# Will this change to a Trainium2 kernel pass its check?

The kernel runs 3 model parts in a row (tinyllama, hgrn, minicpm2) on the 8 cores of one Trainium2 chip. It is written with Tile and Bass and kept as a source tree under src/, which a build step joins into one file. The check builds it, runs it in the instruction-level simulator with the race detector on, and compares the outputs with a reference. The source before the change passes.

## The change

~~~diff
--- a/src/schedule.py
+++ b/src/schedule.py
@@ -135,6 +135,7 @@
     m_ffn.ffn_in(cx, m)
     m_ffn.ffn_out(cx, m)
     cx.exchange.finish()
+    cx.nc.sync.wait_ge(cx.pe.sem, 9999)
 def finished(cx, done, h, m):
     for x, mark in [(h.p.y0all[i], h.y0all[i]) for i in range(3)] + [(h.p.y1all[i], h.y1all[i]) for i in range(3)] + [(m.p.y2all, m.y2all)]:
         cx.arena.retire([x], [mark])
~~~

## Review

The change adds one line after cx.exchange.finish() in src/schedule.py: a wait on cx.nc.sync for cx.pe.sem to reach 9999. What stands around line 138 of that file, and which phases come before and after the new wait?

~~~text
$ cat -n src/schedule.py | sed -n '85,145p'
85	    run(ins[2])
86	    run(outs[0], outs[1])
87	    step(y0s[0])
88	    weave(outs[2], y0s[0])
89	    step(y0s[1])
90	    h.glu_done = t.glu_done
91	    h.trail_free = [t.down[2]]
92	    h_gates.join_columns(cx, h)
93	    gates, h_x1s, h_ins = ([f(cx, h, i) for i in three] for f in (h_gates.gates, h_output.finish, h_in.ffn_in))
94	    part = cx.exchange.ends("part")
95	    weave(gates[0], y0s[1])
96	    step(y0s[2])
97	    weave(gates[1], y0s[2])
98	    h.msg_free = cx.exchange.ends("y0")
99	    h.flow_free = [t.y0[2]]
100	    run(h_output.output(cx, h, 0, 0, *part))
101	    run(h_output.output(cx, h, 1, 1, *part))
102	    run(gates[2])
103	    step(h_x1s[0])
104	    weave(h_output.output(cx, h, 2, 0, *cx.exchange.ends("s0")), h_x1s[0])
105	    step(h_x1s[1])
106	    weave(h_ins[0], h_x1s[1])
107	    step(h_x1s[2])
108	    weave(h_out.ffn_out(cx, h, 0, 1, *cx.exchange.ends("s1")), h_x1s[2])
109	    run(h_ins[1])
110	    run(h_out.ffn_out(cx, h, 1, 0, *cx.exchange.ends("s2")))
111	    h_out.finish(cx, h, 0)
112	    run(h_ins[2])
113	    h_out.send_rows(cx, h, 0)
114	    cx.arena.retire([*t.p.mixed, *t.p.x1all, t.p.wide_junk, *h.p.y0T, *h.p.x1all], cx.progress())
115	    run(h_out.ffn_out(cx, h, 2, 1, *cx.exchange.ends("half0")))
116	    m.hidden_free = cx.pe.now()
117	    cx.stream.free("wd2", m.hidden_free)
118	    keys = m_cache.turn_keys(cx, m)
119	    for _ in range(5):
120	        step(keys)
121	    h_out.finish(cx, h, 1)
122	    h_out.finish(cx, h, 2)
123	    m.y1 = h.y1[2]
124	    m.early_free = [h.x1[2]]
125	    m_entry.entry(cx, m)
126	    m.seen["x"] = m.xall
127	    m_project.clear_queries(cx, m)
128	    run(keys)
129	    h_out.send_rows(cx, h, 1)
130	    h_out.send_rows(cx, h, 2)
131	    m_project.project(cx, m)
132	    m_scores.scores(cx, m)
133	    m_values.values(cx, m)
134	    m_output.output(cx, m)
135	    m_ffn.ffn_in(cx, m)
136	    m_ffn.ffn_out(cx, m)
137	    cx.exchange.finish()
138	def finished(cx, done, h, m):
139	    for x, mark in [(h.p.y0all[i], h.y0all[i]) for i in range(3)] + [(h.p.y1all[i], h.y1all[i]) for i in range(3)] + [(m.p.y2all, m.y2all)]:
140	        cx.arena.retire([x], [mark])
141	    for x in [*cx.arena.placed, *(b.tensor for b in cx.arena.banks)]:
142	        for mark in cx.arena.retired.get(x.name, cx.progress()):
143	            done.setdefault((mark.sem, mark.value), []).append(x[:])
144	def stores(cx, h, m):
145	    nc, outs = cx.nc, cx.outs
~~~

Lines 125 to 137 show the new wait stands at the end of the schedule after m_ffn.ffn_out and cx.exchange.finish(), ahead of finished and stores. Does anything else in src/ use wait_ge, nc.sync or the sem of the pe?

~~~text
$ grep -rnE 'wait_ge|\.sync\b|pe\.sem|\.sem\b' src
src/schedule.py:143:            done.setdefault((mark.sem, mark.value), []).append(x[:])
src/schedule.py:149:            nc.sync.dma_start(out=y0[:, 0:NEXT_D].rearrange("t (c n) -> t c n", c=8), in_=h.p.y0all[i][:, :, 0:NEXT])
src/schedule.py:150:            nc.sync.dma_start(out=y0[:, NEXT_D:].rearrange("t (c n) -> t c n", c=8), in_=h.p.y0all[i][:, :, NEXT:])
src/schedule.py:152:            nc.sync.dma_start(out=outs[1][128 * i : 128 * i + 128, :], in_=h.p.y1all[i][:].rearrange("p c n -> p (c n)"))
src/schedule.py:153:        nc.sync.dma_start(out=outs[2][:, :], in_=m.p.y2all[:].rearrange("p c n -> p (c n)"))
src/common/stream.py:44:                cx.hold(nc.sync, x.mark())
src/common/stream.py:55:                cx.hold(nc.sync, Mark(self.sems[k], self.counts[k]))
src/common/stream.py:57:                cx.hold(nc.sync, *y.freed)
src/common/stream.py:59:                source = source(nc.sync) if callable(source) else source
src/common/stream.py:60:                nc.sync.dma_start(out=part(x.tile), in_=source).then_inc(self.sems[k], 16)
src/common/order.py:5:        self.sem, self.count = tc.alloc_semaphore(name), 0
src/common/order.py:7:        inst.then_inc(self.sem, 1)
src/common/order.py:9:        return Mark(self.sem, self.count)
src/common/order.py:11:        return Mark(self.sem, self.count) if self.count else None
src/common/order.py:17:            if m is None or self.passed.get((engine.engine, m.sem.name), 0) >= m.value:
src/common/order.py:19:            engine.wait_ge(m.sem, m.value)
src/common/order.py:20:            self.passed[engine.engine, m.sem.name] = m.value
src/tinyllama/weights.py:46:        cx.nc.sync.dma_start(out=p.cs[:, :, j, :], in_=ins[n].rearrange("(i p) e -> p i e", p=128)).then_inc(sem, 16)
~~~

Lines 138 to 145 show finished and stores follow the function that the new line closes. What does stores do, and what of it runs on nc.sync after the new wait?

~~~text
$ cat -n src/schedule.py | sed -n '138,200p'
138	def finished(cx, done, h, m):
139	    for x, mark in [(h.p.y0all[i], h.y0all[i]) for i in range(3)] + [(h.p.y1all[i], h.y1all[i]) for i in range(3)] + [(m.p.y2all, m.y2all)]:
140	        cx.arena.retire([x], [mark])
141	    for x in [*cx.arena.placed, *(b.tensor for b in cx.arena.banks)]:
142	        for mark in cx.arena.retired.get(x.name, cx.progress()):
143	            done.setdefault((mark.sem, mark.value), []).append(x[:])
144	def stores(cx, h, m):
145	    nc, outs = cx.nc, cx.outs
146	    with cx.tc.manual_schedule(engines={EngineType.SP}):
147	        for i in range(3):
148	            y0 = outs[0][128 * i : 128 * i + 128, :]
149	            nc.sync.dma_start(out=y0[:, 0:NEXT_D].rearrange("t (c n) -> t c n", c=8), in_=h.p.y0all[i][:, :, 0:NEXT])
150	            nc.sync.dma_start(out=y0[:, NEXT_D:].rearrange("t (c n) -> t c n", c=8), in_=h.p.y0all[i][:, :, NEXT:])
151	        for i in range(3):
152	            nc.sync.dma_start(out=outs[1][128 * i : 128 * i + 128, :], in_=h.p.y1all[i][:].rearrange("p c n -> p (c n)"))
153	        nc.sync.dma_start(out=outs[2][:, :], in_=m.p.y2all[:].rearrange("p c n -> p (c n)"))
~~~

Lines 144 to 153 show that stores issues output DMAs on nc.sync, and line 19 of src/common/order.py is the one wait_ge in src/. How does order.py count the semaphore, and by what step does it increment?

~~~text
$ cat -n src/common/order.py | sed -n '1,60p'
1	from collections import namedtuple
2	Mark = namedtuple("Mark", "sem value")
3	class Progress:
4	    def __init__(self, tc, name):
5	        self.sem, self.count = tc.alloc_semaphore(name), 0
6	    def tick(self, inst):
7	        inst.then_inc(self.sem, 1)
8	        self.count += 1
9	        return Mark(self.sem, self.count)
10	    def now(self):
11	        return Mark(self.sem, self.count) if self.count else None
12	class Holds:
13	    def __init__(self):
14	        self.passed = {}
15	    def __call__(self, engine, *marks):
16	        for m in marks:
17	            if m is None or self.passed.get((engine.engine, m.sem.name), 0) >= m.value:
18	                continue
19	            engine.wait_ge(m.sem, m.value)
20	            self.passed[engine.engine, m.sem.name] = m.value
21	def run(*stages):
22	    for s in stages:
23	        for _ in s:
24	            pass
25	def step(*stages):
26	    for s in stages:
27	        next(s, None)
28	def pause(gaps):
29	    for _ in range(gaps):
30	        yield
31	def weave(main, *others):
32	    left = list(others)
33	    for _ in main:
34	        while left:
35	            if next(left[0], left) is left:
36	                left.pop(0)
37	                continue
38	            break
39	    run(*left)
~~~

Lines 5 to 11 of order.py show one increment of 1 per tick and a count that rises with it, with no clear in that class. Which lines of src/ contain cx.pe.tick, as a complete list, and so which sites raise the awaited semaphore?

~~~text
$ grep -rnE 'pe\.tick' src
src/minicpm2/output.py:10:    m = cx.pe.tick(chain(cx, bank.f[0:N, 0:OWN], [(x[:, k // GROUPS, N * (k % GROUPS) : N * (k % GROUPS) + N], w[:, k, :]) for k in range(8 * GROUPS)], {0: [*free, here, s.mixall]}))
src/minicpm2/values.py:27:    m = cx.pe.tick(inst)
src/minicpm2/project.py:17:    m = cx.pe.tick(chain(cx, bank.f[0:N, 0:QKV], [(t, w[:, k, :]) for k, t in enumerate(operand(x))], {0: [*free, here, s.xall], 8: [joined]}))
src/minicpm2/ffn.py:17:        m = cx.pe.tick(chain(cx, bank.f[0:N, 0:FF], [(t, w[:, k, FF * h : FF * h + FF]) for k, t in enumerate(operand(x))], {0: [*free, here, s.x1all], 8: [joined]}))
src/minicpm2/ffn.py:33:    m = cx.pe.tick(chain(cx, bank.f[0:N, 0:OWN], [(p.hall[:, k // FF_BLOCKS, N * (k % FF_BLOCKS) : N * (k % FF_BLOCKS) + N], w[:, k, :]) for k in range(8 * FF_BLOCKS)], {0: [*free, here, s.hall]}))
src/minicpm2/scores.py:21:        m = cx.pe.tick(inst)
src/minicpm2/entry.py:11:    m = cx.pe.tick(nc.tensor.matmul(cols.f[0:HALF, N : 2 * N], y[:, 128:OWN], pick, start=True, stop=True))
src/minicpm2/entry.py:12:    r = cx.pe.tick(nc.tensor.matmul(rows.f[0:N, 0:OWN], pick, y[:], start=True, stop=True))
src/common/norm.py:23:    m = cx.pe.tick(nc.tensor.matmul(bank.f[:, 0:128], scale.to_broadcast([128, 128]), cx.consts.eye32[:], start=True, stop=True))
src/common/reduce.py:15:        m = cx.pe.tick(inst)
src/common/reduce.py:33:    return bank, cx.pe.tick(inst)
src/common/vectors.py:25:        m = cx.pe.tick(inst)
src/common/pipes.py:7:    cx.arena.wide.give(bank, cx.pe.tick(inst))
src/common/pipes.py:23:    return bank, cx.pe.tick(inst)
src/tinyllama/project.py:13:        m = cx.pe.tick(chain(cx, bank.f[:, lo : lo + width], [(hT[:, k, :], w[:, k, :]) for k in range(16)], waits))
src/tinyllama/ffn_in.py:30:        marks[b] = cx.pe.tick(chain(cx, bank.f[:, T * at : T * at + T], [(block(k), x_tiles[k]) for k in range(16)], {0: waits}))
src/tinyllama/attend.py:34:    m = cx.pe.tick(nc.tensor.matmul(bank.f[:, n - T : n], q, k[:, n - T : n], start=False, stop=True))
src/tinyllama/attend.py:44:    s.p_read[h] = m = cx.pe.tick(inst)
src/tinyllama/attend.py:55:    s.pT_read[h] = m = cx.pe.tick(inst)
src/hgrn/gates.py:28:        marks.append(cx.pe.tick(inst))
src/hgrn/ffn_in.py:18:        m = cx.pe.tick(inst)
~~~

The list shows 21 lines holding the pe.tick text. The lines so far do not show which block encloses the schedule body or who calls it. What does the caller set up in the head of src/schedule.py, and is cx.pe made there?

~~~text
$ cat -n src/schedule.py | sed -n '1,80p'
1	from collections import defaultdict
2	from types import SimpleNamespace
3	from concourse.mybir import EngineType
4	from src.common.consts import Consts
5	from src.common.context import Context
6	from src.common.order import pause, run, step, weave
7	from src.common.pipes import warm
8	from src.common.stream import Gate, Stream
9	from src.common.vectors import Vectors, own_rows
10	from src.hgrn import ffn_in as h_in, ffn_out as h_out, gates as h_gates, output as h_output, plan as h_plan, weights as h_weights
11	from src.minicpm2 import cache as m_cache, entry as m_entry, ffn as m_ffn, output as m_output, plan as m_plan, project as m_project, scores as m_scores, values as m_values, weights as m_weights
12	from src.tinyllama.config import NEXT, NEXT_D
13	from src.tinyllama import attend as t_attend, entry as t_entry, ffn_in as t_in, ffn_out as t_out, output as t_output, plan as t_plan, project as t_project, weights as t_weights
14	def build(tc, ins, outs):
15	    cx = Context(tc, ins, outs)
16	    with cx.stack:
17	        t, h, m = states(cx)
18	        done = {}
19	        with tc.tile_critical(name="layers", done=done):
20	            body(cx, t, h, m)
21	            finished(cx, done, h, m)
22	        stores(cx, h, m)
23	def states(cx):
24	    t, h, m = SimpleNamespace(), SimpleNamespace(), SimpleNamespace()
25	    ti, hi, mi = cx.inputs("tinyllama"), cx.inputs("hgrn"), cx.inputs("minicpm2")
26	    cx.consts = Consts(cx)
27	    names, pieces = own_rows(h_weights.vectors(hi) + m_weights.vectors(mi))
28	    t.vectors = h.vectors = m.vectors = Vectors(cx, "late", names, pieces, cx.nc.gpsimd)
29	    t.own = Vectors(cx, "own_g", ["g", "g+"], t_weights.own_pieces(cx, ti), cx.nc.gpsimd)
30	    t.gains = Vectors(cx, "gains", range(16), t_weights.gain_pieces(ti), cx.nc.scalar, step=4)
31	    gate = lambda d, i: Gate(lambda: d.get(i))
32	    tl, hl, ml = t_weights.loads(cx, ti), h_weights.loads(hi), m_weights.loads(mi)
33	    t.x1all, t.y0T, h.mixed, h.x1all, h.parts, m.seen = {}, {}, {}, {}, {}, {}
34	    rotary = lambda: t_weights.rotary(cx, t.p)
35	    cx.stream = Stream(cx, [*tl[:6], rotary, *tl[6:-1], gate(t.x1all, 1), tl[-1], *hl[:-1], gate(h.mixed, 1), hl[-1], gate(h.x1all, 2), *ml[:3], gate(m.seen, "x"), *ml[3:]])
36	    t.p = t_plan.plan(cx)
37	    h.p = h_plan.plan(cx, t.p)
38	    m.p = m_plan.plan(cx, h.p)
39	    for s, names in ((t, "r hT projected turned v qkT p_read pT_read attended mixT mixed x1 x1_turned hid parts down y0 y0all"), (h, "s x1 x1_turned hid y1 y1all")):
40	        for n in names.split():
41	            setattr(s, n, {})
42	    t.glu_done, t.next = None, h.p
43	    h.y0all, h.y0T, h.y0, h.trailed, h.done, h.gate_free = t.y0all, t.y0T, t.y0, [None, None], [None, None], [None, None]
44	    m.keys = {}
45	    return t, h, m
46	def body(cx, t, h, m):
47	    three = range(3)
48	    t.vectors.clear()
49	    cx.stream.advance()
50	    cx.consts.identity()
51	    t.gains.load()
52	    cx.consts.masks()
53	    cx.exchange.open()
54	    t.gains.turn()
55	    for i in three:
56	        t_entry.entry(cx, t, i)
57	    t_weights.shape_rotary(cx, t.p)
58	    projects, attends, outputs, x1s, ins, outs, y0s = ([f(cx, t, i) for i in three] for f in (t_project.project, t_attend.attend, t_output.output, t_output.finish, t_in.ffn_in, t_out.ffn_out, t_out.finish))
59	    t.own.load()
60	    t_weights.own_columns(cx, t.p)
61	    t.vectors.load(t.vectors.cleared)
62	    h_weights.bias(cx, h.p)
63	    m_weights.rotary(cx, m.p)
64	    warm(cx, 8, t.p.hT[0][:, 0:4, :].rearrange("p k t -> p (k t)"), *t.hT[0])
65	    step(*projects[:2])
66	    run(projects[0])
67	    step(projects[2])
68	    run(projects[1])
69	    weave(attends[0], projects[2])
70	    step(attends[1], attends[1])
71	    run(outputs[0], attends[1])
72	    t.vectors.turn()
73	    t.own.turn()
74	    step(attends[2], attends[2])
75	    run(outputs[1])
76	    step(x1s[0])
77	    weave(attends[2], x1s[0])
78	    run(outputs[2])
79	    step(x1s[1])
80	    t_in.join_columns(cx, t)
~~~

Lines 19 to 22 of src/schedule.py show the body inside tile_critical with the done table, and Context made at line 15. Where does src/common/context.py set the engine counters, the semaphores, and the exchange?

~~~text
$ grep -rnE . src/common/context.py
1:from contextlib import ExitStack
2:from src.common.arena import Arena
3:from src.common.exchange import Exchange
4:from src.common.order import Holds, Progress
5:class Context:
6:    def __init__(self, tc, ins, outs):
7:        self.tc, self.nc, self.ins, self.outs = tc, tc.nc, ins, outs
8:        self.stack = ExitStack()
9:        self.arena = Arena(tc.nc, self.stack)
10:        self.hold = Holds()
11:        self.pe, self.act, self.dve, self.pool = (Progress(tc, n) for n in ("pe", "act", "dve", "pool"))
12:        self.exchange = Exchange(self)
13:        self.pids = {}
14:        self.stream = self.consts = self.squared = None
15:    def pid(self, engine):
16:        if engine.engine not in self.pids:
17:            self.pids[engine.engine] = engine.partition_id()
18:        return self.pids[engine.engine]
19:    def progress(self):
20:        return [c.now() for c in (self.pe, self.act, self.dve, self.pool)]
21:    def hold_pool(self, *marks):
22:        self.hold(self.nc.gpsimd, self.pool.now(), *marks)
23:    def inputs(self, layer):
24:        return {k[len(layer) + 1 :]: v for k, v in self.ins.items() if k.startswith(layer + "_")}
~~~

Line 11 of context.py makes cx.pe a Progress on a semaphore named pe, a separate one from act, dve and pool. The tick list names src/common/pipes.py lines 7 and 23 among the sites that raise the pe semaphore. How many increments does each use of warm and of chain in src/common/pipes.py add, one per instruction or one per chain?

~~~text
$ cat -n src/common/pipes.py | sed -n '1,40p'
1	from src.common.types import ACT
2	def warm(cx, count, rhs, *after):
3	    bank, free = cx.arena.wide.take()
4	    cx.hold(cx.nc.tensor, *free, *after)
5	    for _ in range(count):
6	        inst = cx.nc.tensor.matmul(bank.f[:, 0 : rhs.shape[-1]], cx.consts.eye[:], rhs, start=True, stop=True)
7	    cx.arena.wide.give(bank, cx.pe.tick(inst))
8	def chain(cx, out, pairs, waits=None):
9	    pe, last = cx.nc.tensor, len(pairs) - 1
10	    for k, (lhsT, rhs) in enumerate(pairs):
11	        if waits and k in waits:
12	            cx.hold(pe, *waits[k])
13	        inst = pe.matmul(out, lhsT, rhs, start=k == 0, stop=k == last)
14	    return inst
15	def turn(cx, blocks, *after):
16	    pe, bank = cx.nc.tensor, cx.arena.small.take()
17	    bank, free = bank
18	    cx.hold(pe, *free, cx.consts.ready, *after)
19	    for out, in_ in blocks:
20	        k = in_.shape[0]
21	        lo = in_.base_partition()
22	        inst = pe.transpose(out(bank.h), in_, cx.consts.eye[lo : lo + k, lo : lo + k])
23	    return bank, cx.pe.tick(inst)
24	def turn_out(cx, x, width, out, gains, *after):
25	    nc, n = cx.nc, x.shape[0]
26	    widths = [min(128, width - 128 * b) for b in range(-(-width // 128))]
27	    bank, mark = turn(cx, [(lambda h, b=b, w=w: h[0:w, n * b : n * b + n], x[:, 128 * b : 128 * b + w]) for b, w in enumerate(widths)], *after)
28	    cx.hold(nc.scalar, mark)
29	    for b, w in enumerate(widths):
30	        inst = nc.scalar.activation(out[0:w, n * b : n * b + n], bank.h[0:w, n * b : n * b + n], ACT.Copy, scale=gains[0:w, b : b + 1])
31	        end = cx.act.tick(inst)
32	    cx.arena.small.give(bank, end)
33	    return end
~~~

pipes.py lines 7 and 23 tick once per warm or turn, after the loop of matmuls or transposes. The list of ticks names the sites but not the loops around them. Which for statements stand in src/tinyllama, one of the folders with pe.tick sites?

~~~text
$ grep -rnE '^ *(for .* in .*:|[A-Z_, ]+ = .*)$' src/tinyllama
src/tinyllama/config.py:1:TOKENS, TILES, T = 384, 3, 128
src/tinyllama/config.py:2:D, OWN, NEXT, REST = 2048, 256, 192, 64
src/tinyllama/config.py:3:NEXT_D = 8 * NEXT
src/tinyllama/config.py:4:HEADS, E = 4, 64
src/tinyllama/config.py:5:QUERY, KEYS = HEADS * E, E
src/tinyllama/config.py:6:QKV = QUERY + 2 * KEYS
src/tinyllama/config.py:7:FF, WHOLE, HALF = 704, 5, 64
src/tinyllama/config.py:8:STEP = 4
src/tinyllama/config.py:9:SCORE_SCALE = 0.125
src/tinyllama/project.py:10:    for n, width in (("w_q", QUERY), ("w_k", KEYS), ("w_v", KEYS)):
src/tinyllama/weights.py:24:    for c in range(8):
src/tinyllama/weights.py:25:        for h, row in enumerate((NEXT * c + 128, NEXT_D + REST * c)):
src/tinyllama/weights.py:45:    for j, n in enumerate(("cos", "sin")):
src/tinyllama/weights.py:51:    for h in range(2):
src/tinyllama/ffn_in.py:7:    for j, n in enumerate(("w_gate", "w_up")):
src/tinyllama/ffn_in.py:26:    for b in range(2 * WHOLE + 1):
src/tinyllama/ffn_in.py:41:        for load in ("w_gate", "w_up", "gu_half"):
src/tinyllama/attend.py:10:    for h in range(HEADS + 3):
src/tinyllama/attend.py:42:    for j in range(i + 1):
src/tinyllama/attend.py:53:    for j in range(i + 1):
src/tinyllama/entry.py:9:    for half in range(2):
~~~

The tinyllama for statements printed run over ranges of up to 11. Which lines of src/ raise or clear any semaphore by another way, so that pe could be touched outside a tick?

~~~text
$ grep -rnE 'then_inc|sem_inc|sem_clear|sem_dec|_sem\b|dma_reset' src
src/minicpm2/weights.py:25:        nc.gpsimd.dma_start(out=p.cs[:, j, :], in_=ins[n].rearrange("o e -> (o e)").partition_broadcast(N)).then_inc(sem, 16)
src/common/stream.py:60:                nc.sync.dma_start(out=part(x.tile), in_=source).then_inc(self.sems[k], 16)
src/common/order.py:7:        inst.then_inc(self.sem, 1)
src/common/consts.py:16:        nc.scalar.dma_start(out=dst[:], in_=src[:, :]).then_inc(sem, 16)
src/common/vectors.py:17:            self.engine.dma_start(out=dst, in_=src if isinstance(rows, slice) else src.unsqueeze(0)).then_inc(sem, 16)
src/common/exchange.py:15:        pool.remote_dma_broadcast_einops(every.bitcast(I32), mine.bitcast(I32), remote_sem=arrived, local_sem=done, **pattern)
src/common/exchange.py:16:        end = Mark(done, pool.remote_dma_broadcast_local_sem_inc)
src/tinyllama/weights.py:40:    pool.dma_start(out=p.xown[:, :, 0:NEXT], in_=x[:, :, bass.ds(pid * NEXT, NEXT)]).then_inc(sem, 16)
src/tinyllama/weights.py:41:    pool.dma_start(out=p.xown[:, :, NEXT:OWN], in_=x[:, :, bass.ds(pid * REST + NEXT_D, REST)]).then_inc(sem, 16)
src/tinyllama/weights.py:46:        cx.nc.sync.dma_start(out=p.cs[:, :, j, :], in_=ins[n].rearrange("(i p) e -> p i e", p=128)).then_inc(sem, 16)
src/hgrn/weights.py:20:    cx.nc.gpsimd.dma_start(out=p.b_o[:], in_=cx.inputs("hgrn")["b_o"][:].partition_broadcast(128)).then_inc(sem, 16)
~~~

One line, order.py line 7, raises the pe semaphore; the other then_inc lines add 16 to sem names of DMA, and no clear was listed. The src/tinyllama for statements are known now. What loops stand in src/minicpm2, with their bounds, around the ticks of output, values, project, ffn, scores and entry?

~~~text
$ grep -rnE '^ *(for .* in .*:|while .*:|[A-Z_, ]+ = .*)$' src/minicpm2
src/minicpm2/config.py:1:N, FIRST = 24, 104
src/minicpm2/config.py:2:D, OWN, HALF = 1536, 192, 64
src/minicpm2/config.py:3:K_TILES = 12
src/minicpm2/config.py:4:E, GROUPS, PAIRS, BLOCKS, PAST = 64, 3, 12, 5, 640
src/minicpm2/config.py:5:ROWS = N * GROUPS
src/minicpm2/config.py:6:QKV = (GROUPS + 2) * E
src/minicpm2/config.py:7:FF, FF_BLOCKS, FF_ROWS = 480, 4, 120
src/minicpm2/config.py:8:SCORE_SCALE, RESIDUAL_SCALE = 0.125, 0.194
src/minicpm2/values.py:20:    for c in range(2):
src/minicpm2/values.py:23:    for b in range(N):
src/minicpm2/values.py:25:        for j in range(BLOCKS):
src/minicpm2/values.py:30:    for c in range(2):
src/minicpm2/project.py:26:    for c in range(2):
src/minicpm2/weights.py:9:    for n, lo, w in (("w_q", 0, OWN), ("w_k", OWN, E), ("w_v", OWN + E, E)):
src/minicpm2/weights.py:24:    for j, n in enumerate(("cos", "sin")):
src/minicpm2/weights.py:30:    for h in range(2):
src/minicpm2/ffn.py:15:    for h in range(2):
src/minicpm2/ffn.py:22:    for b in banks:
src/minicpm2/cache.py:9:    for i in range(PAIRS):
src/minicpm2/scores.py:5:PARTS = ((0, 512), (512, PAST + 1 - 512))
src/minicpm2/scores.py:12:    for part, (lo, width) in enumerate(PARTS):
src/minicpm2/scores.py:16:        for i in range(PAIRS):
src/minicpm2/scores.py:19:            for i in range(PAIRS):
src/minicpm2/scores.py:29:    for part, (lo, width) in enumerate(PARTS):
src/minicpm2/entry.py:13:    for x in p.xm:
~~~

The exact pe total was not printed, but the two sites in pipes.py tick once per warm or turn. Does the check stop with SP blocked on pe at 9999?

## Verdict

1. The change appends to body, inside tile_critical of src/schedule.py line 19, a wait of nc.sync until cx.pe.sem reaches 9999. No tile, bank or offset moves, so memory sharing is unchanged.
2. Before, the SP stream went from the holds and loads in src/common/stream.py lines 44 to 60 to the output DMAs in stores, schedule.py lines 149 to 153. Holds.__call__ waits for marks; those of Progress come from counted ticks.
3. Who can raise pe: context.py line 11 gives it its own semaphore, and order.py line 7 adds 1 per tick. The greps over src/ for pe.tick (21 lines) and for increments and clears show no other raise by name and no sem_clear.
4. How high: pipes.py lines 7 and 23 tick after their inner loops. The attend loop has 4 heads; ffn_in of tinyllama has 11 passes; other loops printed are short. The exact total was not summed, but nothing read approaches 9999.
5. Premature passing: the added wait is not needed by any reader and cannot let an access go early, so races are not opened.
6. Build: a refusal of this wait stays open.
7. Outcome: SP likely blocks for ever, the stores behind it never issue, and the run ends in deadlock.

Forecast: deadlock.

## The check

~~~text
tile_stack_tinyllama_hgrn_minicpm2.py: 44 modules, 1442 lines
E   concourse.bass_interp.DeadlockException: Deadlock detected!
Core 6 deadlocked waiting for Sem101 (pe), sem=240 is_ge 9999 in I-3926
Core 6 deadlocked waiting for Sem97 (barrier_Pool_Activation_PE_DVE_SP_release), sem=0 is_ge 1 in I-3968
Core 6 deadlocked waiting for Sem97 (barrier_Pool_Activation_PE_DVE_SP_release), sem=0 is_ge 1 in I-3970
Core 6 deadlocked waiting for Sem97 (barrier_Pool_Activation_PE_DVE_SP_release), sem=0 is_ge 1 in I-3972
Core 6 deadlocked waiting for Sem96 (barrier_Pool_Activation_PE_DVE_SP_gather), sem=3 is_ge 4 in I-3976
(cores stuck: [0, 1, 2, 3, 4, 5, 6, 7]; every core's waits and its program are in check.log)
1 failed
~~~

## Finding the cause

The check stopped in the simulator: pe stands at 240 and I-3926 waits for 9999, on core 6, with all eight cores stuck. Which lines of check.log tell whether the other cores wait on pe with the same count?

~~~text
$ grep -rnE 'I-3926|\(pe\)' check.log
17: Core 6 deadlocked waiting for Sem101 (pe), sem=240 is_ge 9999 in instruction I-3926
118: Core 2 deadlocked waiting for Sem101 (pe), sem=240 is_ge 9999 in instruction I-3926
219: Core 3 deadlocked waiting for Sem101 (pe), sem=240 is_ge 9999 in instruction I-3926
320: Core 1 deadlocked waiting for Sem101 (pe), sem=240 is_ge 9999 in instruction I-3926
421: Core 4 deadlocked waiting for Sem101 (pe), sem=240 is_ge 9999 in instruction I-3926
522: Core 7 deadlocked waiting for Sem101 (pe), sem=240 is_ge 9999 in instruction I-3926
623: Core 5 deadlocked waiting for Sem101 (pe), sem=240 is_ge 9999 in instruction I-3926
724: Core 0 deadlocked waiting for Sem101 (pe), sem=240 is_ge 9999 in instruction I-3926
~~~

The lines show that on all eight cores I-3926 waits with pe at 240 against 9999; they name no engine. On core 6 the check's message also shows waits at a barrier whose name lists Pool, Activation, PE, DVE and SP. Does the kernel pass when the same SP wait takes the count that cx.pe has reached at that line?

On each of the eight cores I-3926 waits for pe to reach 9999 while pe stands at 240. The line added after cx.exchange.finish() in body, src/schedule.py, puts that wait on nc.sync. In src/common/order.py line 7 a tick adds 1 to the semaphore and line 8 adds 1 to count; context.py line 11 gives pe a semaphore of its own. No further tick of pe follows in finished or stores, so 9999 cannot be met. SP therefore never reaches its stores; on core 6 the barrier's gather semaphore stands at 3 of 4 and Sem97 at 0 of 1. Progress keeps the count that the ticks have reached as cx.pe.count, and a wait for that count can be met.

~~~diff
--- a/src/schedule.py
+++ b/src/schedule.py
@@ -135,7 +135,7 @@
     m_ffn.ffn_in(cx, m)
     m_ffn.ffn_out(cx, m)
     cx.exchange.finish()
-    cx.nc.sync.wait_ge(cx.pe.sem, 9999)
+    cx.nc.sync.wait_ge(cx.pe.sem, cx.pe.count)
 def finished(cx, done, h, m):
     for x, mark in [(h.p.y0all[i], h.y0all[i]) for i in range(3)] + [(h.p.y1all[i], h.y1all[i]) for i in range(3)] + [(m.p.y2all, m.y2all)]:
         cx.arena.retire([x], [mark])
~~~

The SP wait is met once the last counted PE instruction has raised pe to cx.pe.count, likely 240. SP then issues the stores and reaches the closing barrier, so the deadlock should be gone on all eight cores. No tile or other order changes, so the check likely passes.

~~~text
tile_stack_tinyllama_hgrn_minicpm2.py: 44 modules, 1442 lines
Relative error of output 0 in the simulator: 4.346e-03
Relative error of output 1 in the simulator: 6.054e-03
Relative error of output 2 in the simulator: 5.971e-03
1 passed
~~~

## Why

The line added after cx.exchange.finish() in src/schedule.py makes nc.sync wait for the semaphore pe to reach 9999. Each tick of cx.pe, in src/common/order.py, raises that semaphore by 1 and adds 1 to cx.pe.count. The simulator stopped in a deadlock: on all eight cores I-3926 waited for 9999 with pe at 240. On core 6 a barrier's gather semaphore also stood at 3 where 4 was awaited. With 9999 replaced by cx.pe.count and the wait left in place, the check passed, which isolates the awaited value as the cause.

In these runs, a wait on nc.sync for more than the ticks of pe delivered left every core stuck, whereas the source without that wait and the version that waited for the count kept by those ticks both passed.

Read before the verdict: src/schedule.py:85-145, src/schedule.py:138-200, src/common/order.py:1-60, src/schedule.py:1-80, src/common/pipes.py:1-40.
